# Will this change to a Trainium2 kernel pass its check?

The kernel runs 3 model parts in a row (opt350, modernb, gemma1b) on the 8 cores of one Trainium2 chip. It is written with Tile and Bass and kept as a source tree under src/, which a build step joins into one file. The check builds it, runs it in the instruction-level simulator with the race detector on, and compares the outputs with a reference. The source before the change passes.

## The change

~~~diff
--- a/src/common/stream.py
+++ b/src/common/stream.py
@@ -1,5 +1,5 @@
 RING = 16
-FULL = (5 << 18, 1 << 18)
+FULL = (7 << 18, 1 << 18)
 START = (6 << 18, 1 << 19)
 RUN = 8192
 ZERO, OTHERS = ("zero",), ("others",)
--- a/src/modernb/layer.py
+++ b/src/modernb/layer.py
@@ -8,11 +8,12 @@
 from src.modernb.probs import close_probs, open_probs
 from src.modernb.project import add_heads, open_sum, second_norm
 Gelu = mybir.ActivationFunctionType.Gelu_apprx_tanh
+def tables(cx, m):
+    m.tables = bands.load_turns(cx, m)
 def begin(cx, m):
     plan.load(cx, m, 0)
     cx.read_pids(cx.sp)
     m.edge = cx.mem.place("m_edge", "act", 30 * 1024, [128, 512])
-    m.tables = bands.load_turns(cx, m)
     m.built = bands.build(cx, m, m.edge)
     cx.dve.tick(cx.dve.eng.memset(m.v[:, :, :, 64:65], 1.0))
 def constants(cx, m, first, then, loads):
--- a/src/opt350/layer.py
+++ b/src/opt350/layer.py
@@ -9,13 +9,14 @@
 from src.opt350.project import first_norm, open_projection, out_projection
 from src.opt350.second_norm import rest as norm_rest
 from src.opt350.second_norm import second_norm, spread_rows
-def begin(cx, t):
+def begin(cx, t, small):
     cx.read_pids(cx.dve)
     t.loaded = cx.stream.run(plan.qkv_loads(cx, t))
     cx.stream.limit, cx.stream.size = FULL
-    t.w = cx.stream.run({**plan.small_loads(cx, t), **plan.out_load(cx, t), **plan.up_loads(cx, t, 0, 1)})
+    t.w = cx.stream.run({**plan.small_loads(cx, t), **plan.out_load(cx, t)})
+    small()
     cx.later_vec = load_vectors(cx, cx.sp, LATER_VECTORS)
-    t.w.update(cx.stream.run({**plan.up_loads(cx, t, 1, 2), **plan.down_loads(cx, t, 0)}))
+    t.w.update(cx.stream.run({**plan.up_loads(cx, t, 0, 2), **plan.down_loads(cx, t, 0)}))
     build_consts(cx)
     t.masks = build_masks(cx, t)
     t.w["xown"] = plan.load_own(cx, t)
--- a/src/schedule.py
+++ b/src/schedule.py
@@ -29,7 +29,7 @@
     flat = lambda x: x[:, :, :].rearrange("p a c -> p (a c)")
     with exchange.alltoall(cx, t.heads[:], t.mixT[:], "R p (S c) -> S p R c") as heads:
         with section(cx, "opt350_heads"):
-            opt.begin(cx, t)
+            opt.begin(cx, t, lambda: modernb.tables(cx, m))
             modernb.begin(cx, m)
             build_consts32(cx)
             gemma.begin(cx, g)
~~~

## Review

The change raises FULL's first number in stream.py from 5 to 7 shifted by 18, moves load_turns before the later vectors, and moves one up load later. Which meaning do limit, size and FULL have in src/common/stream.py, and which semaphores and waits does a stream run use?

~~~text
$ cat -n src/common/stream.py | sed -n '1,80p'
1	RING = 16
2	FULL = (5 << 18, 1 << 18)
3	START = (6 << 18, 1 << 19)
4	RUN = 8192
5	ZERO, OTHERS = ("zero",), ("others",)
6	ALL = ZERO + OTHERS
7	def cuts(n, parts):
8	    at = [n * i // parts for i in range(parts + 1)]
9	    return list(zip(at, at[1:]))
10	class Stream:
11	    def __init__(self, tc, lane):
12	        self.lane = lane
13	        self.ring = [tc.alloc_semaphore(f"stream{i}") for i in range(RING)]
14	        self.used = [()] * RING
15	        self.count = 0
16	        self.flying = []
17	        self.limit, self.size = START
18	    def load(self, dst, src, after=(), who=ALL):
19	        self.lane.see(*after)
20	        if dst.shape[0] > 16 and dst.shape[0] % 16:
21	            even = dst.shape[0] - dst.shape[0] % 16
22	            return [mark for cut in (slice(0, even), slice(even, dst.shape[0])) for mark in self.load(dst[cut], src[cut], (), who)]
23	        if len(dst.shape) == 2:
24	            return [self.piece(dst, src, 2 * dst.shape[0] * dst.shape[1], who)]
25	        rows, tiles, width = dst.shape
26	        marks = []
27	        for left, right in cuts(width, -(-2 * width // RUN)):
28	            size = 2 * rows * tiles * (right - left)
29	            for lo, hi in cuts(tiles, min(-(-size // self.size), tiles)):
30	                piece = (dst[:, lo:hi, left:right], src[:, lo:hi, left:right])
31	                marks.append(self.piece(*piece, size * (hi - lo) // tiles, who))
32	        return marks
33	    def piece(self, dst, src, size, who=ALL):
34	        turn, slot = divmod(self.count, RING)
35	        sem = self.ring[slot]
36	        self.lane.see(*self.used[slot])
37	        self.flying = [x for x in self.flying if x[0] not in self.used[slot]]
38	        while any(sum(n for _, n, cores in self.flying if core in cores) + size > self.limit for core in who):
39	            mark = next(mark for mark, _, cores in self.flying if set(cores) & set(who))
40	            self.lane.see(mark)
41	            self.flying = [x for x in self.flying if x[0] != mark]
42	        cond = None if who == ALL else self.lane.pid == 0 if who == ZERO else self.lane.pid != 0
43	        self.lane.eng.dma_start(out=dst, in_=src, cond=cond, max_dma_last_dim=RUN).then_inc(sem, 16)
44	        self.count += 1
45	        mark = (sem, 16 * (turn + 1))
46	        self.used[slot] = (mark,)
47	        self.flying.append((mark, size, who))
48	        return mark
49	    def run(self, loads, after=(), who=ALL):
50	        return {name: self.load(dst, src, after, who) for name, (dst, src) in loads.items()}
~~~

Limit is the number of bytes in flight before piece() waits on its oldest mark, size the target of one piece, and each ring semaphore is waited before reuse. What does opt350 begin do around the moved up load and the new small() call?

~~~text
$ cat -n src/opt350/layer.py | sed -n '1,75p'
1	from src.common.consts import FIRST_VECTORS, LATER_VECTORS, build_consts, load_vectors
2	from src.common.section import section
3	from src.common.stream import FULL
4	from src.common.ahead import warm
5	from src.opt350 import plan
6	from src.opt350.attention import attention
7	from src.opt350.causal import build_masks
8	from src.opt350.ffn import add_peers, down, down_turned, hidden_own, hidden_peers, open_down, own_base
9	from src.opt350.project import first_norm, open_projection, out_projection
10	from src.opt350.second_norm import rest as norm_rest
11	from src.opt350.second_norm import second_norm, spread_rows
12	def begin(cx, t):
13	    cx.read_pids(cx.dve)
14	    t.loaded = cx.stream.run(plan.qkv_loads(cx, t))
15	    cx.stream.limit, cx.stream.size = FULL
16	    t.w = cx.stream.run({**plan.small_loads(cx, t), **plan.out_load(cx, t), **plan.up_loads(cx, t, 0, 1)})
17	    cx.later_vec = load_vectors(cx, cx.sp, LATER_VECTORS)
18	    t.w.update(cx.stream.run({**plan.up_loads(cx, t, 1, 2), **plan.down_loads(cx, t, 0)}))
19	    build_consts(cx)
20	    t.masks = build_masks(cx, t)
21	    t.w["xown"] = plan.load_own(cx, t)
22	    t.vec = load_vectors(cx, cx.act, FIRST_VECTORS)
23	    dve = cx.dve
24	    dve.tick(dve.eng.memset(t.shift[:], 0.0))
25	    t.ones = dve.tick(dve.eng.memset(t.v[:, :, :, 64:65], 1.0))
26	def heads(cx, t):
27	    attention(cx, t)
28	def open_project(cx, t):
29	    t.open = cx.ring.take(cx.pe)
30	    mark = open_projection(cx, t, t.w, t.open[1])
31	    warm(cx, 5, cx.ring.peek(cx.pe))
32	    return mark
33	def spread_gains(cx, t, spare):
34	    warm(cx, 2, cx.ring.take(cx.pe, spare)[1])
35	    spread_rows(cx, t)
36	    warm(cx, 4, cx.duos[spare])
37	def project(cx, t):
38	    with section(cx, "opt350_project"):
39	        r, acc = t.open
40	        marks = out_projection(cx, t, t.w, acc)
41	        t.wo_free = marks[-1]
42	        warm(cx, 9, cx.side.take(cx.pe))
43	        open_down(cx, t, cx.side.duo, t.w)
44	        s, duo = cx.ring.take(cx.pe)
45	        t.x1 = first_norm(cx, t, acc, marks, duo)
46	        warm(cx, 5, cx.ring.peek(cx.pe))
47	        cx.ring.give(r, t.scaled[0], t.scaled[1])
48	        cx.ring.give(s, *t.x1)
49	def up_own(cx, t, loads):
50	    with section(cx, "opt350_up_own", cx.sp, by_lanes=[t.hidT]):
51	        cx.pe.see(*t.x1)
52	        t.hid_own = hidden_own(cx, t, t.w)
53	        loads(t.hid_own[-1])
54	def peers(cx, t, idle):
55	    with section(cx, "opt350_peers", by_lanes=[t.hidT]):
56	        idle()
57	        own_base(cx, t, cx.duos[3])
58	        t.hid_peers = hidden_peers(cx, t)
59	        t.up_free = cx.pe.last()
60	        down_turned(cx, t, t.w, 0, t.hid_peers)
61	def peers_rest(cx, t):
62	    with section(cx, "opt350_peers_rest", by_lanes=[t.hidT]):
63	        down_turned(cx, t, t.w, 1, t.hid_peers)
64	def down_own(cx, t, loads, waiting, norming):
65	    acc = cx.duos[3]
66	    with section(cx, "opt350_down_own", by_lanes=[t.hidT, t.y0], apart=[cx.act]):
67	        early, t.down_free = down(cx, t, t.w, acc, t.hid_own)
68	        loads(early)
69	        waiting()
70	        marks = add_peers(cx, t, acc)
71	        norming()
72	        warm(cx, 8)
73	        second_norm(cx, t, acc, marks)
74	def rest(cx, t):
75	    norm_rest(cx, t)
~~~

The stream lines read so far leave open which engine owns the lane and what modernb.begin does before load_turns. What stands in src/modernb/layer.py between plan.load, read_pids and load_turns, and who reads m.tables?

~~~text
$ cat -n src/modernb/layer.py | sed -n '1,75p'
1	from concourse import mybir
2	from src.common.consts import N_FIRST, N_ROWS, turn_vectors
3	from src.common.section import section
4	from src.common.ahead import load_table, shift_chunks
5	from src.modernb import bands, mlp, plan, qkv, scores, window
6	from src.modernb.enter import enter
7	from src.modernb.mix import mix
8	from src.modernb.probs import close_probs, open_probs
9	from src.modernb.project import add_heads, open_sum, second_norm
10	Gelu = mybir.ActivationFunctionType.Gelu_apprx_tanh
11	def begin(cx, m):
12	    plan.load(cx, m, 0)
13	    cx.read_pids(cx.sp)
14	    m.edge = cx.mem.place("m_edge", "act", 30 * 1024, [128, 512])
15	    m.tables = bands.load_turns(cx, m)
16	    m.built = bands.build(cx, m, m.edge)
17	    cx.dve.tick(cx.dve.eng.memset(m.v[:, :, :, 64:65], 1.0))
18	def constants(cx, m, first, then, loads):
19	    with section(cx, "modernb_constants", cx.sp):
20	        mark = first()
21	        r, duo = cx.ring.take(cx.pe)
22	        cx.ring.give(r, bands.finish(cx, m, m.edge, m.built, m.tables, duo))
23	        cx.marks["vcols"] = turn_vectors(cx, cx.later_vec, cx.side.take(cx.pe), N_FIRST, N_ROWS)
24	        cx.side.credit = [cx.marks["vcols"]]
25	        loads(mark)
26	        then(r)
27	def slots(cx, m):
28	    with section(cx, "modernb_slots"):
29	        bands.clear_slots(cx, m)
30	def weights(cx, m, batch, after):
31	    plan.load(cx, m, batch, after)
32	def keys(cx, m, y0, ready, meanwhile):
33	    with section(cx, "modernb_keys"):
34	        r, duo = cx.ring.take(cx.pe)
35	        mark = enter(cx, m, y0, ready, duo)
36	        cx.ring.give(r, mark, m.xT_mark)
37	        meanwhile()
38	        m.kv_used = qkv.keys_values(cx, m, m.w, [mark], [])
39	def queries(cx, m, loads):
40	    with section(cx, "modernb_queries", by_lanes=[m.qT]):
41	        m.q_mark = qkv.queries(cx, m, m.w)
42	        loads(m.q_used)
43	def windows(cx, m, acc):
44	    with section(cx, "modernb_windows", by_lanes=[m.win, m.pT]):
45	        m.pad = cx.pool.tick(cx.pool.eng.memset(m.pT[:, 1152:1216], 0.0))
46	        m.opened = scores.open_scores(cx, m, [])
47	        open_sum(cx, m, acc, [])
48	        shift_chunks(cx, 72)
49	        window.cut(cx, cx.act, m, 6, 6, [0])
50	        keys = [window.cut(cx, cx.dve, m, 0, 6, [0, 2, 3]), window.cut(cx, cx.act, m, 0, 6, [1, 4])]
51	        m.kv_free = [keys, window.cut(cx, cx.act, m, 6, 6, [1, 2, 3, 4])]
52	def attention(cx, m, acc):
53	    with section(cx, "modernb_attention"):
54	        scores.close_scores(cx, m, m.opened, [m.kv_free[0], m.q_mark])
55	        scores.lower(cx, m)
56	        v = []
57	        probs = open_probs(cx, m, lambda: v.append(window.values(cx, m, 0, acc, [m.kv_free[1]])))
58	        aug = scores.shift(cx, m, acc, v)
59	        r, duo = cx.ring.take(cx.pe)
60	        v.append(window.values(cx, m, 1, duo, []))
61	        cx.ring.give(r, v[1])
62	        p = close_probs(cx, m, probs, aug)
63	        load_table(cx, Gelu)
64	        m.heads_free = add_heads(cx, m, m.w, acc, mix(cx, m, [*p, *v, m.pad]))
65	        m.h2_mark = second_norm(cx, m, acc, m.heads_free)
66	def feed(cx, m, acc, first, loads):
67	    with section(cx, "modernb_mlp"):
68	        first()
69	        hid = mlp.gate_up(cx, m, m.w, [m.h2_mark])
70	        m.up_free = cx.pe.last()
71	        m.picked = mlp.down(cx, m, m.w, acc, hid)
72	        loads()
73	def out(cx, m, acc):
74	    with section(cx, "modernb_out"):
75	        mlp.turn_out(cx, m, [mlp.keep(cx, m, acc)])
~~~

The stream lines do not show the order of the three models. In src/schedule.py, what is built and placed before opt.begin, and is m fully made by then?

~~~text
$ cat -n src/schedule.py | sed -n '1,80p'
1	from src.common import exchange
2	from src.common.arena import BF, F32
3	from src.common.consts import build_consts32, place_consts
4	from src.common.core import Core
5	from src.common.rings import Side
6	from src.common.section import section
7	from src.gemma1b import layer as gemma
8	from src.gemma1b import plan as gemma_plan
9	from src.modernb import layer as modernb
10	from src.modernb import plan as modernb_plan
11	from src.opt350 import layer as opt
12	from src.opt350 import plan as opt_plan
13	def gathered(cx, name, rows, width):
14	    tile = cx.nc.dram_tensor(name, [8 * rows, width], BF)
15	    return tile, [tile[r * rows:(r + 1) * rows, :] for r in range(1, 8)]
16	def store(cx, out, own, tile, rows):
17	    cx.nc.sync.dma_start(out=out[0:rows, :], in_=own[:])
18	    cx.nc.sync.dma_start(out=out[rows:8 * rows, :], in_=tile[rows:8 * rows, :], cond=cx.sp.pid == 0, max_dma_last_dim=4096)
19	def run(tc, ins, outs):
20	    nc = tc.nc
21	    cx = Core(tc, ins, outs)
22	    cx.side = Side(cx.duos[3])
23	    cx.stat = cx.mem.place("stat", "const", 7168, [128, 64], F32)
24	    place_consts(cx)
25	    t, m, g = opt_plan.place(cx), modernb_plan.place(cx), gemma_plan.place(cx)
26	    y0_in, y0_slots = gathered(cx, "y0_in", 96, 1024)
27	    y1_in, y1_slots = gathered(cx, "y1_in", 48, 768)
28	    acc = cx.duos[3]
29	    flat = lambda x: x[:, :, :].rearrange("p a c -> p (a c)")
30	    with exchange.alltoall(cx, t.heads[:], t.mixT[:], "R p (S c) -> S p R c") as heads:
31	        with section(cx, "opt350_heads"):
32	            opt.begin(cx, t)
33	            modernb.begin(cx, m)
34	            build_consts32(cx)
35	            gemma.begin(cx, g)
36	            opt.heads(cx, t)
37	        heads.send()
38	        heads.finish()
39	    tokens = [[flat(t.x1P[:, d, 4 * h:4 * h + 4, :]) for d in range(3)] for h in (0, 1)]
40	    sums = [[flat(x) for x in half] for half in t.part_in]
41	    with exchange.four(cx, tokens[0] + tokens[1] + sums[0] + sums[1], 2) as peers:
42	        modernb.constants(cx, m, lambda: opt.open_project(cx, t), lambda spare: opt.spread_gains(cx, t, spare), lambda sent: (
43	            t.w.update(cx.stream.run(opt_plan.down_loads(cx, t, 1), [sent])), modernb.weights(cx, m, 1, [])))
44	        opt.project(cx, t)
45	        for h in (0, 1):
46	            peers.send(tokens[h], [flat(t.x1T[:, 4 * h:4 * h + 4, :])] * 3)
47	        opt.up_own(cx, t, lambda sent: (gemma.keys(cx, g, 0, [sent, t.east_free]), gemma.keys(cx, g, 1, [t.wo_free]),
48	                                        modernb.weights(cx, m, 2, [])))
49	        opt.peers(cx, t, lambda: gemma.clear(cx, g, t))
50	        peers.send(sums[0], [flat(x) for x in t.part_out[0]])
51	        opt.peers_rest(cx, t)
52	        peers.send(sums[1], [flat(x) for x in t.part_out[1]])
53	        modernb.slots(cx, m)
54	    pieces = lambda x: [flat(x[:, 6 * h:6 * h + 6, :]) for h in (0, 1)]
55	    links = {-2: ([flat(m.kv[0])], [flat(m.last)]), -1: (pieces(m.kv[1]), pieces(m.mine)),
56	             1: (pieces(m.kv[2]), pieces(m.mine)), 2: ([flat(m.kv[3])], [flat(m.first)])}
57	    with exchange.neighbours(cx, links):
58	        opt.down_own(cx, t, lambda sent: gemma.key_weights(cx, g, m, t, sent), lambda: gemma.turn_waiting(cx, g),
59	                     lambda: gemma.turn_norming(cx, g))
60	        modernb.keys(cx, m, t.y0, t.y0_marks, lambda: opt.rest(cx, t))
61	    modernb.queries(cx, m, lambda sent: gemma.attention_weights(cx, g, m, t, sent))
62	    with exchange.long(cx, [y0_slots, y1_slots]) as rows:
63	        modernb.windows(cx, m, acc)
64	        rows.send(0, t.y0[:])
65	    modernb.attention(cx, m, acc)
66	    with exchange.gather(cx, g.x2all[:].rearrange("p r j c -> p r (j c)"), g.x2[:].rearrange("p j c -> p (j c)"),
67	                         "R p c -> S p R c") as x2:
68	        modernb.feed(cx, m, acc, lambda: gemma.small(cx, g), lambda: gemma.mlp_weights(cx, g, m))
69	    with exchange.from_zero(cx, g.got[:], [g.pack[:, r, :] for r in range(8)]):
70	        gemma.tokens(cx, g, m)
71	    modernb.out(cx, m, acc)
72	    gemma.attention(cx, g)
73	    x2.send()
74	    rows.send(1, m.y1[:])
75	    x2.finish()
76	    quarter = [slice(288 * q, 288 * q + 288) for q in range(4)]
77	    with exchange.to_zero(cx, [[g.parts[16 * r:16 * r + 16, cut] for cut in quarter] for r in range(1, 8)],
78	                          [g.part_out[32 * q:32 * q + 16, :] for q in range(4)], rows):
79	        gemma.feed(cx, g)
80	    store(cx, outs[0], t.y0, y0_in, 96)
~~~

m exists before opt.begin and m.tables is read in bands.finish. In src/modernb/bands.py, which lane, offset, pid and condition does load_turns use, and does it need read_pids(cx.sp) or plan.load(cx, m, 0) first?

~~~text
$ cat -n src/modernb/bands.py | sed -n '1,65p'
1	from concourse import bass, mybir
2	from src.common.consts import OUT
3	from src.modernb.config import HALF, KT, OWN, REACH, WIN
4	ALU = mybir.AluOpType
5	def load_turns(cx, t):
6	    for i, name in enumerate(("modernb_cos", "modernb_sin")):
7	        src = cx.ins[name][:, :].rearrange("(p k) i -> p (k i)", k=3)
8	        cx.sp.eng.dma_start(out=t.turnrows[:, i, :], in_=src).then_inc(cx.turn_sem, 16)
9	    return (cx.turn_sem, 32)
10	def build(cx, t, edge):
11	    pool = cx.pool
12	    pool.tick(pool.eng.memset(edge[:], OUT))
13	    pool.do(pool.eng.memset(t.mask[:], 0.0))
14	    pool.do(pool.eng.memset(edge[:, REACH:REACH + 384], 0.0))
15	    for p in (0, 64):
16	        rows = t.mask[p:p + OWN, :]
17	        pool.do(pool.eng.affine_select(rows, rows, pattern=[[1, WIN]], compare_op=ALU.is_ge, fill=OUT, base=0,
18	                                       channel_multiplier=-1))
19	        pool.do(pool.eng.affine_select(rows, rows, pattern=[[-1, WIN]], compare_op=ALU.is_ge, fill=OUT, base=2 * REACH,
20	                                       channel_multiplier=1))
21	    pool.do(pool.eng.memset(t.sel[:], 1.0))
22	    for sign, base in ((-1, 0), (1, 1)):
23	        pool.do(pool.eng.affine_select(t.sel[:], t.sel[:], pattern=[[2 * sign, KT], [0, HALF]], compare_op=ALU.is_ge,
24	                                       fill=0.0, base=base, channel_multiplier=-sign))
25	    for half in (0, 1):
26	        src = cx.ident[:].rearrange("p (a h c) -> p a h c", a=2, h=2)[:, :, 1 - half, :]
27	        out = t.rot[:].rearrange("p (a h c) -> p a h c", a=2, h=2)[:, :, half, :]
28	        pool.do(pool.eng.tensor_copy(out, src))
29	    for i, value in enumerate((-1.0, 1.0, -1.0, 1.0)):
30	        pool.do(pool.eng.memset(t.sign[32 * i:32 * i + 32, :], value))
31	    return pool.last()
32	def clear_slots(cx, t):
33	    pool = cx.pool
34	    for slot in t.kv:
35	        pool.tick(pool.eng.memset(slot[:], 0.0))
36	def finish(cx, t, edge, built, turned, duo):
37	    pe, act, dve = cx.pe, cx.act, cx.dve
38	    dve.see(built)
39	    start = dve.pid * OWN
40	    mark = dve.tick(dve.eng.tensor_tensor(t.mask[:], t.mask[:], edge[:, bass.ds(start, WIN)], ALU.add))
41	    dve.see(turned)
42	    rows = t.turnrows[:].rearrange("p i (k c) -> p (i k) c", k=3).unsqueeze(2).to_broadcast([16, 6, 4, 32])
43	    copied = dve.tick(dve.eng.tensor_copy(t.turns[:].rearrange("p i k (a c) -> p (i k) a c", a=4), rows))
44	    pe.see(mark)
45	    for k in (0, 1):
46	        last = pe.eng.matmul(duo[0:HALF, k * OWN:(k + 1) * OWN], lhsT=t.mask[0:OWN, k * HALF:(k + 1) * HALF],
47	                             rhs=cx.ident[0:OWN, 0:OWN], start=k == 0, stop=k == 1)
48	    full = pe.tick(last)
49	    pe.see(copied)
50	    for i in (0, 1):
51	        for k in range(3):
52	            at = 512 + i * OWN + k
53	            last = pe.eng.matmul(duo[:, at:at + OWN - k:3], lhsT=t.turns[:, i, k, :], rhs=cx.ident[0:16, 0:16],
54	                                 start=i == k == 0, stop=i == 1 and k == 2)
55	    dve.see(full, pe.tick(last))
56	    dve.tick(dve.eng.tensor_copy(t.maskT[:].rearrange("p k q -> p (k q)"), duo[0:HALF, 0:2 * OWN]))
57	    dve.tick(dve.eng.tensor_copy(t.cosT[:], duo[:, 512:512 + OWN]))
58	    return dve.tick(dve.eng.tensor_scalar_mul(t.sinT[:], duo[:, 512 + OWN:512 + 2 * OWN], t.sign[:, 0:1]))
~~~

schedule.py places t, m and g before begin. Which lanes, pids, stream owner and semaphores does src/common/core.py create?

~~~text
$ cat -n src/common/core.py | sed -n '1,80p'
1	from src.common.arena import Arena
2	from src.common.lanes import Lane
3	from src.common.rings import DuoRing
4	from src.common.stream import Stream
5	class Core:
6	    def __init__(self, tc, ins, outs):
7	        nc = tc.nc
8	        self.tc, self.nc, self.ins, self.outs = tc, nc, ins, outs
9	        self.pe = Lane(tc, nc.tensor, "pe")
10	        self.act = Lane(tc, nc.scalar, "act")
11	        self.dve = Lane(tc, nc.vector, "dve")
12	        self.pool = Lane(tc, nc.gpsimd, "pool")
13	        self.sp = Lane(tc, nc.sync, "sp")
14	        self.lanes = (self.pe, self.act, self.dve, self.pool, self.sp)
15	        self.fin = tc.alloc_semaphore("fin")
16	        self.mem = Arena(nc)
17	        self.duos = self.mem.duos
18	        self.stream = Stream(tc, self.sp)
19	        self.ring = DuoRing(self.duos[:3])
20	        self.marks, self.tables = {}, 0
21	        self.vec_sem = [tc.alloc_semaphore("vec_sp"), tc.alloc_semaphore("vec_act")]
22	        self.own_sem = tc.alloc_semaphore("own")
23	        self.gain_sem = tc.alloc_semaphore("gain")
24	        self.turn_sem = tc.alloc_semaphore("turn")
25	    def in_order(self):
26	        self.tc.no_sync_barrier()
27	    def read_pids(self, *lanes):
28	        for lane in lanes:
29	            lane.pid = lane.eng.partition_id()
~~~

load_turns uses sp.eng, turn_sem and turnrows, with no pid and no weight: those lines need nothing from modernb.begin. Hazards: A, ring or turn counts; B, sp blocking; C, orders lost by fewer limit waits. How does see() in src/common/lanes.py emit and skip waits?

~~~text
$ cat -n src/common/lanes.py | sed -n '1,80p'
1	class Lane:
2	    def __init__(self, tc, engine, name):
3	        self.eng = engine
4	        self.sem = tc.alloc_semaphore(name)
5	        self.n = 0
6	        self.seen = {}
7	    def tick(self, inst):
8	        inst.then_inc(self.sem, 1)
9	        self.n += 1
10	        return (self.sem, self.n)
11	    def last(self):
12	        return (self.sem, self.n)
13	    def see(self, *marks):
14	        for mark in marks:
15	            if isinstance(mark, list):
16	                self.see(*mark)
17	                continue
18	            sem, count = mark
19	            if count > self.seen.get(sem.num, 0):
20	                self.eng.wait_ge(sem, count)
21	                self.seen[sem.num] = count
22	    def do(self, inst):
23	        mark = self.tick(inst)
24	        self.see(mark)
25	        return mark
~~~

Hazards A and C need each user of the stream, its limit and turn_sem, which the printed lines show in part. Where does src use them?

~~~text
$ grep -rnE 'stream\.|FULL|turn_sem|vec_sem|\.flying|\.limit' src
src/opt350/layer.py:3:from src.common.stream import FULL
src/opt350/layer.py:14:    t.loaded = cx.stream.run(plan.qkv_loads(cx, t))
src/opt350/layer.py:15:    cx.stream.limit, cx.stream.size = FULL
src/opt350/layer.py:16:    t.w = cx.stream.run({**plan.small_loads(cx, t), **plan.out_load(cx, t), **plan.up_loads(cx, t, 0, 1)})
src/opt350/layer.py:18:    t.w.update(cx.stream.run({**plan.up_loads(cx, t, 1, 2), **plan.down_loads(cx, t, 0)}))
src/gemma1b/layer.py:21:    g.staged[s] = cx.stream.load(*plan.cache(cx, "k", s, g.kst[s][:]), after=after)
src/gemma1b/layer.py:23:    g.values += cx.stream.load(*plan.cache(cx, "v", s, g.v[:, s, 0:17, :]), after=after)
src/gemma1b/layer.py:32:    g.w.update(cx.stream.run(plan.projections(cx, g, ("wv",)), after=[t.up_free], who=ZERO))
src/gemma1b/layer.py:37:    g.w.update(cx.stream.run(plan.projections(cx, g, ("wk", "wq")), after=[t.down_free], who=ZERO))
src/gemma1b/layer.py:39:    g.w["wo"] = cx.stream.load(*plan.rows(cx, "w_o", g.wo[:]), after=[m.kv_used])
src/gemma1b/plan.py:114:        t.w[name] = t.w.get(name, []) + cx.stream.load(dst, w, after, who)
src/modernb/plan.py:67:        t.w[name] = t.w.get(name, []) + cx.stream.load(getattr(t, name)[:, lo:hi, :], src[:, lo:hi, :], after)
src/modernb/bands.py:8:        cx.sp.eng.dma_start(out=t.turnrows[:, i, :], in_=src).then_inc(cx.turn_sem, 16)
src/modernb/bands.py:9:    return (cx.turn_sem, 32)
src/schedule.py:43:            t.w.update(cx.stream.run(opt_plan.down_loads(cx, t, 1), [sent])), modernb.weights(cx, m, 1, [])))
src/common/core.py:21:        self.vec_sem = [tc.alloc_semaphore("vec_sp"), tc.alloc_semaphore("vec_act")]
src/common/core.py:24:        self.turn_sem = tc.alloc_semaphore("turn")
src/common/stream.py:2:FULL = (5 << 18, 1 << 18)
src/common/stream.py:16:        self.flying = []
src/common/stream.py:17:        self.limit, self.size = START
src/common/stream.py:37:        self.flying = [x for x in self.flying if x[0] not in self.used[slot]]
src/common/stream.py:38:        while any(sum(n for _, n, cores in self.flying if core in cores) + size > self.limit for core in who):
src/common/stream.py:39:            mark = next(mark for mark, _, cores in self.flying if set(cores) & set(who))
src/common/stream.py:41:            self.flying = [x for x in self.flying if x[0] != mark]
src/common/stream.py:47:        self.flying.append((mark, size, who))
src/common/consts.py:56:    sem = cx.vec_sem[lane is cx.act]
~~~

see() waits on each stream mark not yet seen. Which gemma loads have an empty or weak after list, so that limit waits might have guarded them (hazard C)?

~~~text
$ cat -n src/gemma1b/layer.py | sed -n '1,80p'
1	from concourse import mybir
2	from src.common.section import section
3	from src.common.ahead import load_table, warm
4	from src.common.stream import OTHERS, ZERO
5	from src.gemma1b import attention as att
6	from src.gemma1b import cache, plan
7	from src.gemma1b.finish import finish, residual
8	from src.gemma1b.heads import heads, new_value
9	from src.gemma1b.heads import project as project_tokens
10	from src.gemma1b.heads import weights as factor_weights
11	from src.gemma1b.mlp import choose, down, hidden, shares
12	from src.gemma1b.project import project
13	from src.modernb import plan as modernb_plan
14	Exp = mybir.ActivationFunctionType.Exp
15	Gelu = mybir.ActivationFunctionType.Gelu_apprx_tanh
16	def begin(cx, g):
17	    plan.load_gain(cx, g)
18	    cx.pool.tick(cx.pool.eng.memset(g.pad, 0.0))
19	    g.shared = shares(cx, g)
20	def keys(cx, g, s, after):
21	    g.staged[s] = cx.stream.load(*plan.cache(cx, "k", s, g.kst[s][:]), after=after)
22	def values(cx, g, s, after=()):
23	    g.values += cx.stream.load(*plan.cache(cx, "v", s, g.v[:, s, 0:17, :]), after=after)
24	def turn_waiting(cx, g):
25	    cache.turn_keys(cx, g, cx.dve)
26	def turn_norming(cx, g):
27	    for _ in range(4):
28	        cache.turn_keys(cx, g, cx.act, cx.act)
29	def key_weights(cx, g, m, t, sent):
30	    modernb_plan.load(cx, m, 3, [sent])
31	    values(cx, g, 1, [t.wo_free])
32	    g.w.update(cx.stream.run(plan.projections(cx, g, ("wv",)), after=[t.up_free], who=ZERO))
33	def clear(cx, g, t):
34	    cache.clear_values(cx, g, [t.wo_free])
35	def attention_weights(cx, g, m, t, sent):
36	    modernb_plan.load(cx, m, 4, [sent])
37	    g.w.update(cx.stream.run(plan.projections(cx, g, ("wk", "wq")), after=[t.down_free], who=ZERO))
38	    values(cx, g, 0, g.keys_turned)
39	    g.w["wo"] = cx.stream.load(*plan.rows(cx, "w_o", g.wo[:]), after=[m.kv_used])
40	def mlp_weights(cx, g, m):
41	    for name, after in (("wgate", m.up_free), ("wup", m.up_free), ("wdown", m.picked)):
42	        plan.mlp_load(cx, g, name, [after], OTHERS)
43	def small(cx, g):
44	    cache.clear_new(cx, g)
45	    g.weighted = factor_weights(cx, g)
46	    cache.gains(cx, g)
47	def tokens(cx, g, m):
48	    with section(cx, "gemma1b_tokens"):
49	        projected = project_tokens(cx, g, g.w, m.y1T, [m.picked])
50	        marks = heads(cx, g, m.y1T, projected)
51	        for name in ("wgate", "wup", "wdown"):
52	            plan.mlp_load(cx, g, name, [marks[0]], ZERO)
53	def attention(cx, g):
54	    with section(cx, "gemma1b_attention"):
55	        load_table(cx, Exp)
56	        q = g.got[:, 0:16].rearrange("p (f h c) -> p f h c", f=2, h=4)
57	        k, v = (g.got[:, at:at + 4].rearrange("p (f c) -> p f c", f=2) for at in (16, 20))
58	        x = g.got[:, 24:36].rearrange("p (j c) -> p j c", j=6)
59	        cx.dve.tick(cx.dve.eng.tensor_copy(g.x[:, 0:6, :], x))
60	        cx.dve.tick(cx.dve.eng.tensor_copy(g.x[:, 6:9, :], x[:, 0:3, :]))
61	        r, duo, full = att.scores(cx, g, q, k, g.keys_turned)
62	        value = new_value(cx, g, v, [])
63	        shifted = att.peak(cx, g, duo, full)
64	        mix = att.weigh(cx, g, r, duo, shifted, [value, *g.values])
65	        load_table(cx, Gelu)
66	        project(cx, g, g.w, [mix])
67	        choose(cx, g)
68	        warm(cx, 12, cx.ring.peek(cx.pe))
69	def feed(cx, g):
70	    with section(cx, "gemma1b_mlp"):
71	        down(cx, g, g.w, [hidden(cx, g, g.w)])
72	        cx.sp.see(g.w["wdown"])
73	def last(cx, g):
74	    with section(cx, "gemma1b_residual"):
75	        rest = residual(cx, g)
76	    with section(cx, "gemma1b_finish"):
77	        finish(cx, g, rest)
~~~

The consumers of the weights decide whether their reads wait for each load. Which src lines see w[...] marks or use t.w and the small rows?

~~~text
$ grep -rnE 'w\[|loaded|later_vec|rows0|gm0|\.vec\b' src
src/opt350/layer.py:14:    t.loaded = cx.stream.run(plan.qkv_loads(cx, t))
src/opt350/layer.py:17:    cx.later_vec = load_vectors(cx, cx.sp, LATER_VECTORS)
src/opt350/layer.py:21:    t.w["xown"] = plan.load_own(cx, t)
src/opt350/layer.py:22:    t.vec = load_vectors(cx, cx.act, FIRST_VECTORS)
src/opt350/project.py:15:    add_row(cx, t, acc, 0, [w["rows0"], cx.marks["ones"]])
src/opt350/project.py:16:    pe.see(w["xown"])
src/opt350/project.py:23:    pe.see(w["wo"])
src/opt350/plan.py:56:        "rows0": (t.gm[OWN:OWN + 1, 0, :], row("b_o")), "rows1": (t.gm[OWN:OWN + 1, 1, :], row("b_down")),
src/opt350/plan.py:57:        "gm0": (t.gmrow[0:1, :], row("g_m")), "gm1": (t.gmrow[64:65, :], row("b_m")),
src/opt350/plan.py:68:    return {f"wup{c}": (t.wup[:, :, c * 512:(c + 1) * 512], w[:, :, c * 512:(c + 1) * 512]) for c in range(lo, hi)}
src/opt350/plan.py:71:    return {f"wdown{c}": (t.wdown[:, c * 4:(c + 1) * 4, :], w[:, c * 4:(c + 1) * 4, :])}
src/opt350/attention.py:14:    cx.marks["vcols"] = turn_vectors(cx, t.vec, cx.side.duo, 0, N_FIRST)
src/opt350/ffn.py:17:        pe.see(w[f"wup{bank}"])
src/opt350/ffn.py:53:                pe.see(ready[m], w[f"wdown{m // 4}"])
src/opt350/ffn.py:67:                pe.see(ready[m], w[f"wdown{m // 4}"])
src/opt350/ffn.py:77:    add_row(cx, t, acc, 1, [w["rows1"]])
src/opt350/scores.py:41:    t.low[i] = dve.tick(dve.eng.tensor_tensor(t.shift[:, i, 1::64], neg, t.shift[:, i, 0::64], ALU.subtract))
src/opt350/scores.py:44:    pe.see(t.low[i], *side.credit)
src/opt350/second_norm.py:7:        pe.see(t.w[f"gm{i}"])
src/opt350/second_norm.py:11:            last = pe.eng.matmul(duo[0:OWN, cut], lhsT=cx.ones[row, 0:OWN], rhs=t.gmrow[row, cut], start=True, stop=True)
src/opt350/qkv.py:12:        pe.see(t.loaded[f"x{b}"], cx.marks["ident"])
src/opt350/qkv.py:28:        pe.see(t.loaded[name])
src/opt350/qkv.py:40:    pe.see(t.loaded["wv"])
src/gemma1b/layer.py:39:    g.w["wo"] = cx.stream.load(*plan.rows(cx, "w_o", g.wo[:]), after=[m.kv_used])
src/gemma1b/layer.py:72:        cx.sp.see(g.w["wdown"])
src/gemma1b/mlp.py:43:        pe.see(w[name])
src/gemma1b/mlp.py:68:    pe.see(w["wdown"], *ready)
src/gemma1b/project.py:10:    pe.see(w["wo"], *ready)
src/gemma1b/plan.py:16:    t.wdown = cx.low[0:HALF, 0:8 * D].rearrange("p (a n) -> p a n", a=8)
src/gemma1b/plan.py:114:        t.w[name] = t.w.get(name, []) + cx.stream.load(dst, w, after, who)
src/gemma1b/heads.py:24:        pe.see(w[name])
src/gemma1b/heads.py:40:    read = act.tick(act.eng.copy(t.vraw[:], raw[:, 0]))
src/gemma1b/heads.py:50:    qk = raw[:, 1:6]
src/modernb/layer.py:23:        cx.marks["vcols"] = turn_vectors(cx, cx.later_vec, cx.side.take(cx.pe), N_FIRST, N_ROWS)
src/modernb/mlp.py:17:            pe.see(w[name])
src/modernb/mlp.py:32:            pe.see(w["wdown"], ready[m // 5])
src/modernb/project.py:12:        pe.see(w["wo"], mark)
src/modernb/plan.py:67:        t.w[name] = t.w.get(name, []) + cx.stream.load(getattr(t, name)[:, lo:hi, :], src[:, lo:hi, :], after)
src/modernb/qkv.py:12:    rounded = act.tick(act.eng.copy(raw[:].rearrange("p j c -> p (j c)"), bank))
src/modernb/qkv.py:14:    swapped = pe.tick(pe.eng.matmul(rot_bank, lhsT=t.rot[:], rhs=raw[:].rearrange("p j c -> p (j c)"), start=True, stop=True))
(48 lines in all)
~~~

Hazard C is closed for a read of a stream tile when its reader sees the mark. Which gemma lines see the staged keys, values and gain marks?

~~~text
$ grep -rnE '\.see\(' src/gemma1b
src/gemma1b/layer.py:72:        cx.sp.see(g.w["wdown"])
src/gemma1b/mlp.py:16:    pe.see(*ready)
src/gemma1b/mlp.py:19:    dve.see(pe.tick(last))
src/gemma1b/mlp.py:20:    pool.see(dve.tick(dve.eng.tensor_scalar(t.ms4[:], cell, 1.0 / D, EPS, op0=ALU.mult, op1=ALU.add)))
src/gemma1b/mlp.py:31:    dve.see(t.shared)
src/gemma1b/mlp.py:36:    pe.see(scaled(cx, t))
src/gemma1b/mlp.py:43:        pe.see(w[name])
src/gemma1b/mlp.py:51:    act.see(rstd, full[0])
src/gemma1b/mlp.py:53:    dve.see(rstd, full[1], gelu)
src/gemma1b/mlp.py:57:    pe.see(hid)
src/gemma1b/mlp.py:61:    dve.see(pe.tick(last))
src/gemma1b/mlp.py:68:    pe.see(w["wdown"], *ready)
src/gemma1b/mlp.py:74:    dve.see(pe.tick(last))
src/gemma1b/project.py:10:    pe.see(w["wo"], *ready)
src/gemma1b/project.py:12:    act.see(standing(cx, duo, t.wo, t.mixT, KT, OWN))
src/gemma1b/project.py:15:    dve.see(squared)
src/gemma1b/project.py:20:    dve.see(mark)
src/gemma1b/rms.py:8:    dve.see(*ready)
src/gemma1b/rms.py:14:    pe.see(mark)
src/gemma1b/rms.py:19:    dve.see(full)
src/gemma1b/rms.py:20:    pool.see(dve.tick(dve.eng.tensor_scalar(t.ms2[:, 0:n], bank[:, 0:n], 1.0 / count, EPS, op0=ALU.mult, op1=ALU.add)))
src/gemma1b/rms.py:24:    dve.see(*ready)
src/gemma1b/finish.py:11:    pe.see(high, low)
src/gemma1b/finish.py:33:    act.see(full[0])
src/gemma1b/finish.py:35:    dve.see(full[1])
src/gemma1b/finish.py:37:    dve.see(factor(cx, t, x2[:, 512:513], t.sum4[:], t.sumsq[:], squared), scaled, done)
src/gemma1b/attention.py:9:    pe.see(*ready)
src/gemma1b/attention.py:24:    dve.see(full)
src/gemma1b/attention.py:27:    pe.see(mark)
src/gemma1b/attention.py:29:    dve.see(turned)
src/gemma1b/attention.py:33:    pe.see(mark)
src/gemma1b/attention.py:38:    act.see(shifted)
src/gemma1b/attention.py:42:    pe.see(p)
src/gemma1b/attention.py:45:    dve.see(sums)
src/gemma1b/attention.py:49:    pe.see(*ready)
src/gemma1b/attention.py:56:    dve.see(pe.tick(last))
src/gemma1b/cache.py:19:            pe.see(t.staged[s])
src/gemma1b/cache.py:21:        lane.see(pe.tick(last))
src/gemma1b/cache.py:35:    pool.see(*ready)
src/gemma1b/cache.py:40:    dve.see(t.gain_in)
(58 lines in all)
~~~

Which lines of modernb see the weight marks and set the free marks that later loads wait for?

~~~text
$ grep -rnE 'see\(|q_used|kv_used|picked' src/modernb
src/modernb/mix.py:7:    pe.see(*ready)
src/modernb/mix.py:16:    dve.see(pe.tick(last))
src/modernb/mix.py:24:        pe.see(dve.tick(dve.eng.tensor_tensor(t.mix[:, tiles, :], src[:, tiles, 0:64], scale, ALU.mult)))
src/modernb/mix.py:30:        act.see(pe.tick(last))
src/modernb/layer.py:38:        m.kv_used = qkv.keys_values(cx, m, m.w, [mark], [])
src/modernb/layer.py:42:        loads(m.q_used)
src/modernb/layer.py:71:        m.picked = mlp.down(cx, m, m.w, acc, hid)
src/modernb/probs.py:30:        pe.see(augmented[a])
src/modernb/probs.py:34:        act.see(pe.tick(last))
src/modernb/window.py:13:    pe.see(*ready)
src/modernb/window.py:17:    dve.see(pe.tick(last))
src/modernb/mlp.py:10:    pe.see(*ready)
src/modernb/mlp.py:17:            pe.see(w[name])
src/modernb/mlp.py:19:        act.see(full[0])
src/modernb/mlp.py:22:        dve.see(full[1], g)
src/modernb/mlp.py:32:            pe.see(w["wdown"], ready[m // 5])
src/modernb/mlp.py:38:    dve.see(full)
src/modernb/mlp.py:41:    cx.act.see(t.picked)
src/modernb/mlp.py:45:    pe.see(*ready)
src/modernb/mlp.py:50:    dve.see(pe.tick(last))
src/modernb/project.py:7:    pe.see(*ready)
src/modernb/project.py:12:        pe.see(w["wo"], mark)
src/modernb/enter.py:15:    dve.see(rstd)
src/modernb/enter.py:19:    dve.see(full)
src/modernb/enter.py:22:    act.see(full)
src/modernb/bands.py:38:    dve.see(built)
src/modernb/bands.py:41:    dve.see(turned)
src/modernb/bands.py:44:    pe.see(mark)
src/modernb/bands.py:49:    pe.see(copied)
src/modernb/bands.py:55:    dve.see(full, pe.tick(last))
src/modernb/scores.py:8:    pe.see(*ready)
src/modernb/scores.py:20:    pe.see(*ready)
src/modernb/scores.py:31:        dve.see(marks[b])
src/modernb/scores.py:38:    dve.see(dve.last())
src/modernb/scores.py:43:    pe.see(t.low, *ready)
src/modernb/scores.py:45:    dve.see(pe.tick(pe.eng.transpose(bank, t.shift[:].rearrange("p j two -> p (j two)"), cx.ident[:])))
src/modernb/qkv.py:7:    cx.pe.see(*ready)
src/modernb/qkv.py:11:    act.see(full)
src/modernb/qkv.py:13:    pe.see(rounded)
src/modernb/qkv.py:17:    dve.see(rounded, *ready)
(45 lines in all)
~~~

Stream readers see their marks in ffn.py, project.py, cache.py and both mlp.py files; the ready lists in qkv.py stay unopened. Does the check confirm that the changed kernel passes?

## Verdict

1. The change lets 7 << 18 bytes fly instead of 5 << 18, moves wup0 behind the later vectors, and issues the turn loads before them.
2. Ring counts: the stream order small, wo, wup0, wup1, wdown0 is unchanged, so are sizes and slots. stream.py line 36 still waits for the slot's last mark before reuse. Hazard A is closed for the ring counts.
3. Turn count: bands.py lines 6-9 issue two loads for 32; dve sees that mark at line 41. The loads use no pid, so read_pids(cx.sp) may follow. Hazard A is closed for the turn count.
4. Lost limit waits, the heaviest risk: they ordered DMA completions with later sp instructions. Readers see marks themselves: ffn.py 17, 53, 67, 77; project.py 15, 23; second_norm.py 7; cache.py 19; both mlp.py. Overwrites keep after lists such as up_free, down_free, kv_used and picked. The modernb qkv.py readers were not opened; their wait is likely in ready, which stays open.
5. Blocking: sp waits in the changed lines target only its issued loads, and a larger limit waits less.
6. m exists before opt.begin. The kernel likely passes.

Forecast: passes.

## The check

~~~text
tile_stack_opt350_modernb_gemma1b.py: 49 modules, 2356 lines
Relative error of output 0 in the simulator: 3.932e-03
Relative error of output 1 in the simulator: 6.187e-03
Relative error of output 2 in the simulator: 8.826e-03
1 passed
~~~

## What the pass rests on

The check passed, with relative errors of 3.932e-03, 6.187e-03 and 8.826e-03. The turn loads moved by the change are guarded by the wait in src/modernb/bands.py line 41. Does the check fail at the copy from turnrows when that wait is gone?

dve.see(turned) in src/modernb/bands.py line 41 makes dve wait until turn_sem holds 32, thus until both moved loads into turnrows have landed, before the tensor_copy of line 43 reads them. The sp loads of the turns carry no tick of a lane. Without the wait the copy should be unordered with both sp writes, even when the simulated bytes arrive early, so the race detector should report a read against a DMA write.

~~~diff
--- a/src/modernb/bands.py
+++ b/src/modernb/bands.py
@@ -38,7 +38,6 @@
     dve.see(built)
     start = dve.pid * OWN
     mark = dve.tick(dve.eng.tensor_tensor(t.mask[:], t.mask[:], edge[:, bass.ds(start, WIN)], ALU.add))
-    dve.see(turned)
     rows = t.turnrows[:].rearrange("p i (k c) -> p (i k) c", k=3).unsqueeze(2).to_broadcast([16, 6, 4, 32])
     copied = dve.tick(dve.eng.tensor_copy(t.turns[:].rearrange("p i k (a c) -> p (i k) a c", a=4), rows))
     pe.see(mark)
~~~

Data race: the race detector should stop the run with a RaceCondition on m_turnrows, between the sp dma_start of bands.py line 8 and the dve tensor_copy of line 43.

~~~text
tile_stack_opt350_modernb_gemma1b.py: 49 modules, 2355 lines
E   concourse.bass_interp.WorkerRaceCondition: Worker process crashed during simulation: 1 (exit code 1), 2 (exit code 1), 3 (exit code 1), 4 (exit code 1), 5 (exit code 1), 6 (exit code 1), 7 (exit code 1), 8 (exit code 1)
E   Worker 1 raised bass_rust.RaceCondition: Single-core race (core 0)
E   READ(timed_kernel/m_turnrows_177) without proper synchronization with prior op WRITE(timed_kernel/m_turnrows_177) that updates turn to 16, but this READ only waited on turn >= 0. The prior op is SDMA packets on HWDGE queue of SP (qSPDynamicHW) engines 0,1,2,3,4,5,6,7,8,9,10,11,12,13,14,15 (#21 on engine 0).
E   Prior Instruction I-306 :  SP DMACopy out=[dt.bfloat16@timed_kernel/m_turnrows_177_set:[[192, 16], [1, 96]]] in=[dt.bfloat16@modernb_cos_set:[[96, 16], [1, 96]]] queue=qSPDynamicHW mode=Copy oob_is_err=True cce_op=AluOpType.bypass single_packet=False ant_dge_precooked=True  update:S[turn]+=16 layer=timed_kernel
E   Current Instruction I-990 : DVE TensorCopy out=[dt.bfloat16@timed_kernel/m_turns_176_set:[[768, 16], [1, 768]]] in=[dt.bfloat16@timed_kernel/m_turnrows_177_set:[[192, 16], [32, 6], [0, 4], [1, 32]]]  update:S[dve]++1 layer=timed_kernel
E   Prior WRITE AP: PhysicalAccessPattern(ap=[[192, 16], [1, 96]], offset=0, dtype=dt.bfloat16, dynamic_ap_info=None, memref='timed_kernel/m_turnrows_177', memsetref='timed_kernel/m_turnrows_177_set', shape_register=None, bass_ap=None)
E   Current READ AP: PhysicalAccessPattern(ap=[[192, 16], [32, 6], [0, 4], [1, 32]], offset=0, dtype=dt.bfloat16, dynamic_ap_info=None, memref='timed_kernel/m_turnrows_177', memsetref='timed_kernel/m_turnrows_177_set', shape_register=None, bass_ap=None)
E   Shadow view of prior WRITE:229
E   Shadow view of current READ:538
E   Prior Instruction Traceback:
E     File "test_sim_stack_opt350_modernb_gemma1b.py", line 1161, in test_tile_stack_opt350_modernb_gemma1b
E       _rtest()
E     File "test_sim_stack_opt350_modernb_gemma1b.py", line 867, in test_tile_stack_opt350_modernb_gemma1b
E       _ret = tile_stack_opt350_modernb_gemma1b_kernel(tc, ins, outs)
E     File "src/main.py:8, in tile_stack_opt350_modernb_gemma1b_kernel
E       schedule__run(tc, ins, outs)
E     File "src/schedule.py:32, in schedule__run
E       opt350_layer__begin(cx, t, lambda: modernb_layer__tables(cx, m))
E     File "src/opt350/layer.py:17, in opt350_layer__begin
E       small()
E     File "src/schedule.py:32, in <lambda>
E       opt350_layer__begin(cx, t, lambda: modernb_layer__tables(cx, m))
E     File "src/modernb/layer.py:12, in modernb_layer__tables
E       m.tables = modernb_bands__load_turns(cx, m)
E     File "src/modernb/bands.py:8, in modernb_bands__load_turns
E       cx.sp.eng.dma_start(out=t.turnrows[:, i, :], in_=src).then_inc(cx.turn_sem, 16)
E   Current Instruction Traceback:
E     File "test_sim_stack_opt350_modernb_gemma1b.py", line 1161, in test_tile_stack_opt350_modernb_gemma1b
E       _rtest()
E     File "test_sim_stack_opt350_modernb_gemma1b.py", line 867, in test_tile_stack_opt350_modernb_gemma1b
E       _ret = tile_stack_opt350_modernb_gemma1b_kernel(tc, ins, outs)
E     File "src/main.py:8, in tile_stack_opt350_modernb_gemma1b_kernel
E       schedule__run(tc, ins, outs)
E     File "src/schedule.py:42, in schedule__run
E       modernb_layer__constants(cx, m, lambda: opt350_layer__open_project(cx, t), lambda spare: opt350_layer__spread_gains(cx, t, spare), lambda sent: (
E     File "src/modernb/layer.py:23, in modernb_layer__constants
E       cx.ring.give(r, modernb_bands__finish(cx, m, m.edge, m.built, m.tables, duo))
E     File "src/modernb/bands.py:42, in modernb_bands__finish
E       copied = dve.tick(dve.eng.tensor_copy(t.turns[:].rearrange("p i k (a c) -> p (i k) a c", a=4), rows))
E   caused by RuntimeError: in instruction I-990: OpDebugInfo(OpDebugInfoData { op_name: None, tensorizer_id: None, filename: Some("tile_stack_opt350_modernb_gemma1b.py"), lineno: Some(1419), bass_funcname: Some("modernb_bands__finish"), kernel_name: Some("test_tile_stack_opt350_modernb_gemma1b:timed_kernel"), 
E   (The other workers' errors are in this exception's `raised`, and on stderr.)
1 failed
~~~

## Why

The change issues the two turn loads of src/modernb/bands.py before the later vectors; each still writes part of m_turnrows and raises turn_sem by 16. In finish, dve.see(turned) still waits for 32 before the tensor_copy reads that tile. The changed kernel passed with this wait; without it, the run stopped with a RaceCondition between the SP write of m_turnrows and the DVE read, which had waited only for turn >= 0. No run isolates the raised stream limit or the later wup0 load: piece() in src/common/stream.py still waits for a slot's last mark before reuse, and pe.see in src/opt350/ffn.py still waits for the wup marks, but neither wait was removed. In these runs the copy from m_turnrows held with its wait for both loads on turn_sem and raced without it.

Read before the verdict: src/common/stream.py:1-80, src/opt350/layer.py:1-75, src/modernb/layer.py:1-75, src/schedule.py:1-80, src/modernb/bands.py:1-65, src/common/core.py:1-80, src/common/lanes.py:1-80, src/gemma1b/layer.py:1-80.
